# Will this change to a Trainium2 kernel pass its check?

The kernel runs 3 model parts in a row (ditl, santa, persimmon) on the 8 cores of one Trainium2 chip. It is written with Tile and Bass and kept as a source tree under src/, which a build step joins into one file. The check builds it, runs it in the instruction-level simulator with the race detector on, and compares the outputs with a reference. The source before the change passes.

## The change

~~~diff
--- a/src/persimmon/layer.py
+++ b/src/persimmon/layer.py
@@ -17,9 +17,11 @@
     weights.values(env, js)
 def load_output(env):
     weights.out(env)
+def level(env):
+    m = env.santa
+    return lambda s: ln.level(env, env.persimmon, s, (m.ya, m.yb), m.pairs32)
 def norm(env):
-    m = env.santa
-    ln.run(env, env.persimmon, (m.ya, m.yb), m.pairs32)
+    ln.run(env, env.persimmon)
 def share(env, cc, slot, slot2):
     m, ys = env.persimmon, (env.santa.ya, env.santa.yb)
     exchange.from_core_7(env, cc, slot, m.hs[:], lambda r: m.h[:])
@@ -31,9 +33,10 @@
     out.base(env, env.persimmon)
 def score(env):
     def step(s, t):
-        if t == 0:
+        if t == 1:
             turns.place(env, env.persimmon, s)
-        scores.part(env, env.persimmon, s, t)
+        for j in ((), (0,), (1, 2))[t]:
+            scores.part(env, env.persimmon, s, j)
     return step
 def maxima(env):
     softmax.maxima(env, env.persimmon)
--- a/src/persimmon/ln.py
+++ b/src/persimmon/ln.py
@@ -2,12 +2,16 @@
 from src.common.section import section
 from src.common.types import ADD, BF16, MUL
 from src.persimmon import config as cfg
-def run(env, m, x, pairs):
+def level(env, m, s, x, pairs):
+    nc, c = env.nc, env.consts
+    norm.square(nc, s, m.work, 2)
+    norm.level(nc, s, m.xn[:], [part[:] for part in x], m.work, 2, cfg.EPS, c.minus_half, m.power, pairs, env.arena.bank(1))
+    s.free(s.pe, pairs)
+    s.free(s.dve, *x, m.xn, m.work, m.power, *env.arena.banks(0))
+    s.free(s.pool, m.power, c.minus_half)
+def run(env, m):
     nc, c, a = env.nc, env.consts, env.arena
     with section(env, "c_ln") as s:
-        norm.square(nc, s, m.work, 2)
-        norm.level(nc, s, m.xn[:], [part[:] for part in x], m.work, 2, cfg.EPS, c.minus_half, m.power, pairs, a.bank(1))
-        nc.tensor.wait_ge(s.dve.sem, s.dve.n)
         ps = a.bank(0).bitcast(BF16)[:, 0 : 16 * 48]
         for k in range(cfg.KT):
             for lo in (0, 64):
@@ -19,7 +23,6 @@
         n = s.dve.up(nc.vector.tensor_tensor(out=t, in0=ps.rearrange("p (k t) -> p k t", k=16), in1=wide(0), op=MUL))
         nc.vector.wait_ge(s.dve.sem, n)
         s.dve.up(nc.vector.tensor_tensor(out=m.h[:], in0=t, in1=wide(1), op=ADD))
-        s.free(s.pe, m.xn, c.ident, pairs)
-        s.free(s.dve, *x, m.xn, m.work, m.t, m.h, m.gb, m.power, *a.banks(0))
-        s.free(s.pool, m.power, c.minus_half)
+        s.free(s.pe, m.xn, c.ident)
+        s.free(s.dve, m.t, m.h, m.gb, *a.banks(0))
 
--- a/src/santa/layer.py
+++ b/src/santa/layer.py
@@ -33,17 +33,19 @@
         out.load(env, m)
         persimmon.load(env)
         env.stream.behind(m.xt, m.kv)
-        weights.up(env, range(4))
         persimmon_weights.keys(env)
+        weights.up(env, (0, 1))
         warm.up(env, 24, 3)
         qkv.later(env, m)
         attention.run(env, m, out.Products(env, m, 1, (1, 3)))
         for i in range(4):
             give(cc, 3, m, 1, i)
+    env.stream.behind(*(getattr(m, f"po1{n}") for n in range(4)))
+    weights.up(env, (2, 3))
     at = {name: env.pack_b.at[name][0] for name in env.pack_b.at}
     env.b_up, gains = at["b_up"], (at["g_m"], at["b_m"])
-    landing = [getattr(m, f"zo0{n}")[:] for n in range(4)] + [m.h2s1[:], m.h2s0[:]]
-    with tc.collective(replica_groups=ALL, shared_outs=landing, sems=4) as cc:
+    landing = [getattr(m, f"zo0{n}")[:] for n in range(4)] + [m.h2s1[:], m.h2s0[:], env.y0_all[:, :, :]]
+    with tc.collective(replica_groups=ALL, shared_outs=landing, sems=5) as cc:
         rest, one, two = out.Products(env, m, 0, (1, 3, 6, 7)), ln.Second(env, m, 1, c.power3), ln.Second(env, m, 0, c.power4)
         out.products(env, rest, 3, 1)
         give(cc, 0, m, 0, 0)
@@ -69,6 +71,7 @@
         out.sums(env, m, 0, 0, x, 1)
         ffn.up(env, m, 1, 1, env.b_up)
         env.stream.pause()
+        ditl.finish(env, cc, 4)
         with section(env, "b_ln2b", 0) as s:
             out.add(env, m, s, 0, 1, x)
             two.spread(s)
@@ -96,14 +99,12 @@
         env.nc.sync.dma_start(out=env.outs[1][384 * g : 384 * g + 384, cols].rearrange("(r i) f -> r i f", i=48), in_=env.y1[g][nb])
 def block_1(env):
     tc, m, stream = env.tc, env.santa, env.stream
-    landing = [m.z0[:], m.z1[:], m.z2[:], m.z3[:], env.y1[1][0:2], env.y0_all[:, :, :]]
-    with tc.collective(replica_groups=ALL, shared_outs=landing, sems=7) as cc:
+    landing = [m.z0[:], m.z1[:], m.z2[:], m.z3[:], env.y1[1][0:2]]
+    with tc.collective(replica_groups=ALL, shared_outs=landing, sems=6) as cc:
         for nb in range(4):
             down(env, cc, nb, 1, nb)
             stream.pause()
-            if nb == 0:
-                ditl.finish(env, cc, 6)
-            else:
+            if nb:
                 persimmon.load_projection(env, nb - 1)
             if nb > 1:
                 add_up(env, cc, 2 + nb, 1, nb - 2, nb % 2)
@@ -119,7 +120,7 @@
         stream.pause()
         persimmon.load_values(env, (0,))
         add_up(env, cc, 2, 1, 3, 0, 7)
-        ffn.up(env, m, 0, 2, env.b_up)
+        ffn.up(env, m, 0, 2, env.b_up, persimmon.level(env))
         stream.pause()
         persimmon.norm(env)
         persimmon.share(env, cc, 0, 5)
~~~

## Review

The diff moves ditl.finish and the landing entry env.y0_all into an earlier collective, and it also moves the weights.up loads and the first half of the persimmon norm. This look, from the hunks in src/santa/layer.py, asks in what order the sections, streams and calls stand around those hunks before the change.

~~~text
$ cat -n src/santa/layer.py | sed -n '1,80p'
1	from src.common import exchange, warm
2	from src.common.section import section
3	from src.common.types import ALL
4	from src.ditl import layer as ditl
5	from src.persimmon import layer as persimmon
6	from src.persimmon import weights as persimmon_weights
7	from src.santa import attention, ffn, fold, ln, out, plan, qkv, weights
8	def load(env):
9	    env.santa = env.arena.table("b", plan.TABLE)
10	    env.pack_b = fold.load(env, env.santa)
11	    out.build(env, env.santa)
12	def early(env):
13	    nc, m = env.nc, env.santa
14	    env.pack_b.turn(nc, env.arena.bank(3), env.consts.ident)
15	    fold.bias(env, m)
16	    weights.out(env)
17	def give(cc, slot, m, g, i):
18	    nb = out.ORDER[i]
19	    zs = [getattr(m, f"zo{g}{n}")[:] for n in out.ORDER[i - 1 : i + 1]] if i % 2 else None
20	    exchange.scatter(cc, slot + i // 2, getattr(m, f"zo{g}{nb}")[:], getattr(m, f"po{g}{nb}")[:], "R (S i) t f -> S (R i) t f", i=16, wait=i % 2 == 1, acquire=zs)
21	def attention_half(env):
22	    tc, m, x, c = env.tc, env.santa, env.ditl.y, env.consts
23	    landing = [m.xs0[:], m.xs1[:], m.kvs[:]] + [getattr(m, f"zo1{n}")[:] for n in range(4)]
24	    with tc.collective(replica_groups=ALL, shared_outs=landing, sems=5) as cc:
25	        warm.up(env, 2, 7)
26	        ln.first(env, m, x)
27	        exchange.gather(cc, 0, m.xs1[:], m.xt[:, 1], "R p k i -> S p R k i")
28	        env.pack_b.out(env.nc, m.cols[:], "b_q", "b_m")
29	        fold.bias_out(env, m)
30	        qkv.keys_values(env, m)
31	        exchange.gather(cc, 1, m.kvs[:], m.kv[:], "R p k t -> S p R k t")
32	        exchange.gather(cc, 2, m.xs0[:], m.xt[:, 0], "R p k i -> S p R k i")
33	        out.load(env, m)
34	        persimmon.load(env)
35	        env.stream.behind(m.xt, m.kv)
36	        weights.up(env, range(4))
37	        persimmon_weights.keys(env)
38	        warm.up(env, 24, 3)
39	        qkv.later(env, m)
40	        attention.run(env, m, out.Products(env, m, 1, (1, 3)))
41	        for i in range(4):
42	            give(cc, 3, m, 1, i)
43	    at = {name: env.pack_b.at[name][0] for name in env.pack_b.at}
44	    env.b_up, gains = at["b_up"], (at["g_m"], at["b_m"])
45	    landing = [getattr(m, f"zo0{n}")[:] for n in range(4)] + [m.h2s1[:], m.h2s0[:]]
46	    with tc.collective(replica_groups=ALL, shared_outs=landing, sems=4) as cc:
47	        rest, one, two = out.Products(env, m, 0, (1, 3, 6, 7)), ln.Second(env, m, 1, c.power3), ln.Second(env, m, 0, c.power4)
48	        out.products(env, rest, 3, 1)
49	        give(cc, 0, m, 0, 0)
50	        out.sums(env, m, 1, 0, x, 0)
51	        out.products(env, rest, 3, 1)
52	        give(cc, 0, m, 0, 1)
53	        with section(env, "b_ln2", 0) as s:
54	            out.add(env, m, s, 1, 1, x)
55	            one.spread(s)
56	            one.level(s, lambda: rest.run(s, 2, dve=False))
57	            env.nc.tensor.wait_ge(s.dve.sem, s.dve.n)
58	            one.turn(s, gains)
59	        give(cc, 0, m, 0, 2)
60	        give(cc, 0, m, 0, 3)
61	        exchange.gather(cc, 2, m.h2s1[:], m.h21[:], "R p k i -> S p R k i")
62	        env.stream.behind(m.h21)
63	        weights.down(env)
64	        persimmon.coefficients(env)
65	        persimmon.turn_keys(env, range(12), 0)
66	        out.add_bias(env, m, 1)
67	        ffn.up(env, m, 1, 0, env.b_up)
68	        env.stream.pause()
69	        out.sums(env, m, 0, 0, x, 1)
70	        ffn.up(env, m, 1, 1, env.b_up)
71	        env.stream.pause()
72	        with section(env, "b_ln2b", 0) as s:
73	            out.add(env, m, s, 0, 1, x)
74	            two.spread(s)
75	        ffn.up(env, m, 1, 2, env.b_up, two.level)
76	        env.stream.pause()
77	        with section(env, "b_ln2c", 1) as s:
78	            two.turn(s, gains)
79	        exchange.gather(cc, 3, m.h2s0[:], m.h20[:], "R p k i -> S p R k i")
80	        ffn.up(env, m, 1, 3, env.b_up)
~~~

The lines gave the order: weights.up(range(4)) stood before attention.run, and ditl.finish now comes after the second ffn.up at line 70. This look, from the names weights.up, stream.behind and ditl.finish, asks where these are defined and used, and who else touches y0_all and po1.

~~~text
$ grep -rnE 'po1|po\{|y0_all|def finish|stream\.|\"w_?up|wu[0-9]|def up|def level|pairs32|\"(ya|yb|xn|work|power)\"|power[0-9]?\b.*(tile|alloc|table)' src
src/ditl/layer.py:47:        env.stream.behind(m.xt)
src/ditl/layer.py:66:    env.stream.behind(m.mix0, m.mix1)
src/ditl/layer.py:73:def finish(env, cc, slot):
src/ditl/layer.py:75:    exchange.to_core_0(env, cc, slot, [env.y0_all[r] for r in range(8)], m.y[:], env.y0_all[:, :, :])
src/ditl/layer.py:81:            env.nc.sync.dma_start(out=rows.rearrange("i r f -> r i f"), in_=env.y0_all[:, p : p + n, :])
src/ditl/plan.py:6:    "xn": ([128, 1024], BF16, A + 6 * KB),
src/ditl/plan.py:7:    "work": ([128, 64], F32, A + 8 * KB),
src/ditl/mod.py:20:    nc, c, n, w = env.nc, env.consts, TILES[part], env.stream.get(f"a_mod{part}")
src/ditl/weights.py:4:    env.stream.load(f"a_mod{part}", [128, cols.stop - cols.start], lambda t: [(t[:], env.ins["ditl_w_mod"][:, cols])], slot=(0, 6)[part])
src/ditl/weights.py:7:        env.stream.load(f"a_{name}{j}", [128, 4, 1024], lambda t, j=j: [(t[:], tiled(env.ins[f"ditl_w_{name}"], 4 * j, 4))], slot=slots[j])
src/ditl/weights.py:9:    env.stream.load("a_qkv", [128, 3, 8, 128], lambda t: [(t[:, i], env.ins[f"ditl_w_{n}"].rearrange("(p k) c -> p k c", k=8)) for i, n in enumerate("qkv")], slot=2)
src/ditl/weights.py:12:def up(env, js):
src/ditl/weights.py:15:        env.stream.load(f"a_up{j}", [128, 8, 512], lambda t, part=part: [(t[:], tiled(env.ins["ditl_w_up"], 0, 8, part))], slot=(10, 11, 0, 1, 2, 3, 4, 5)[j])
src/ditl/ffn.py:8:def up(env, m):
src/ditl/ffn.py:13:            ps, w, hid = a.bank(4 + j % 4), env.stream.get(f"a_up{j}"), hidden(m)[j // 2]
src/ditl/ffn.py:37:            w = env.stream.get(f"a_down{k // 4}")
src/ditl/ffn.py:46:                s.free(s.pe, env.stream.get(f"a_down{k // 4}"))
src/ditl/ffn.py:53:        s.free(s.pe, *hidden(m), m.brow, c.ones, *(env.stream.get(f"a_down{j}") for j in (6, 7)))
src/ditl/qkv.py:15:    nc, a, c, w = env.nc, env.arena, env.consts, env.stream.get("a_qkv")
src/ditl/out.py:16:    ws = [env.stream.get(f"a_o{j}") for j in range(2)]
src/common/norm.py:25:def level(nc, s, out, x, w, groups, eps, minus_half, power, pairs, bank, idle=lambda: None):
src/common/warm.py:11:def up(env, n, bank, which=0):
src/common/section.py:6:    def up(self, inst, by=1):
src/common/env.py:8:        self.y0_all = self.nc.dram_tensor("y0_all", [8, 128, 1024], BF16)
src/santa/layer.py:20:    exchange.scatter(cc, slot + i // 2, getattr(m, f"zo{g}{nb}")[:], getattr(m, f"po{g}{nb}")[:], "R (S i) t f -> S (R i) t f", i=16, wait=i % 2 == 1, acquire=zs)
src/santa/layer.py:35:        env.stream.behind(m.xt, m.kv)
src/santa/layer.py:62:        env.stream.behind(m.h21)
src/santa/layer.py:68:        env.stream.pause()
src/santa/layer.py:71:        env.stream.pause()
src/santa/layer.py:76:        env.stream.pause()
src/santa/layer.py:81:        env.stream.pause()
src/santa/layer.py:99:    landing = [m.z0[:], m.z1[:], m.z2[:], m.z3[:], env.y1[1][0:2], env.y0_all[:, :, :]]
src/santa/layer.py:103:            stream.pause()
src/santa/layer.py:115:        stream.pause()
src/santa/layer.py:119:        stream.pause()
src/santa/layer.py:123:        stream.pause()
src/santa/layer.py:127:        stream.pause()
src/santa/layer.py:129:        stream.pause()
src/santa/layer.py:133:        stream.pause()
src/santa/layer.py:140:        stream.pause()
(84 lines in all)
~~~

ditl.finish at src/ditl/layer.py:73-75 sends m.y to y0_all with exchange.to_core_0; the po1 tiles appear as exchange sources at src/santa/layer.py:20. The printed lines did not show where stream.behind is defined. From the many env.stream calls, this look asks what behind, load and pause do in the stream class, likely in src/common/stream.py.

~~~text
$ cat -n src/common/stream.py | sed -n '1,60p'
1	from src.common.types import BF16, KB
2	SLOT = 8 * KB
3	SLOTS = 12
4	RING = 104 * KB
5	CACHE = 80 * KB
6	class Stream:
7	    def __init__(self, env):
8	        self.env, self.loads = env, {}
9	        self.sems = [env.tc.alloc_semaphore(f"slot{i}") for i in range(SLOTS + 3)]
10	        self.gate, self.held = env.tc.alloc_semaphore("gate"), 0
11	        self.paused = env.tc.alloc_semaphore("paused")
12	    def behind(self, *sources):
13	        sp = self.env.nc.sync
14	        with self.env.tc.tile_critical(name="behind", done={(self.paused, 1): [t[:] for t in sources]}):
15	            sp.clobber_nop([sp.lower_ap(t[:]) for t in sources])
16	            sp.nop().then_inc(self.paused, 1)
17	    def pause(self):
18	        self.held += 1
19	        with self.env.tc.tile_critical(name="pause", done={(self.paused, 1): []}):
20	            self.env.nc.sync.wait_ge(self.gate, self.held)
21	            self.env.nc.sync.nop().then_inc(self.paused, 1)
22	    def close(self):
23	        self.behind(*{t.name: t for t in self.loads.values()}.values())
24	    def go(self, engine):
25	        engine.nop().then_inc(self.gate, 1)
26	    def load(self, name, shape, srcs, slot):
27	        at = RING + slot * SLOT if slot < SLOTS else CACHE + (slot - SLOTS) * SLOT
28	        t = self.env.arena.place(f"w_{name}", shape, BF16, at)
29	        parts, done, sem = srcs(t), {}, self.sems[slot]
30	        with self.env.tc.tile_critical(name=f"load_{name}", done=done):
31	            for view, src in parts:
32	                self.env.nc.sync.dma_start(out=view, in_=src).then_inc(sem, 16)
33	            done[(sem, 16 * len(parts))] = [t[:]]
34	        self.loads[name] = t
35	        return t
36	    def get(self, name):
37	        return self.loads[name]
~~~

stream.behind makes the SP queue clobber the named tiles in a critical and count paused; load places a tile whose slot is below 12 at a ring slot (line 27: 104 KB plus slot times 8 KB). Whether po1 is source or destination was not shown. From exchange.scatter and to_core_0, this look asks how each orders its sends, waits and acquisitions in src/common/exchange.py.

~~~text
$ cat -n src/common/exchange.py | sed -n '1,60p'
1	from contextlib import contextmanager
2	from concourse import mybir
3	from concourse.replica_groups import get_cc_xor_peer_info
4	from src.common.types import CORES
5	class Due:
6	    total = {}
7	def _land(cc, slot, inc, wait, acquire, sources=()):
8	    key = (id(cc), slot)
9	    Due.total[key] = Due.total.get(key, 0) + inc
10	    if wait:
11	        cc.wait_inc(cc.sems[slot], Due.total.pop(key), acquire=acquire if isinstance(acquire, list) else [acquire], acquire_for_writing=list(sources))
12	def gather(cc, slot, dst, src, pattern, wait=True, acquire=None):
13	    inc = cc.remote_dma_broadcast_einops(dst, src, remote_sem=cc.sems[slot], repeat=pattern)
14	    _land(cc, slot, inc, wait, dst if acquire is None else acquire)
15	def scatter(cc, slot, dst, src, pattern, wait=True, acquire=None, **sizes):
16	    inc = cc.remote_dma_broadcast_einops(dst, src, remote_sem=cc.sems[slot], rearrange=pattern, sizes=sizes or None)
17	    _land(cc, slot, inc, wait, dst if acquire is None else acquire)
18	def to_core_0(env, cc, slot, dst, src, whole):
19	    for arm in env.tc.SwitchCoreId([mybir.EngineType.Pool], n=128):
20	        rank = arm.logical % CORES
21	        peers = [get_cc_xor_peer_info(arm.logical - rank + r, r, node_id_4=arm.node_id_4) for r in range(CORES)]
22	        to = peers[rank]
23	        cc.remote_dma(dst[rank], src, remote_sem=cc.sems[slot], pid=to.peer_pid, routing_id=to.peer_routing_id, dma_engine_mask=to.peer_dma_mask)
24	        if rank == 0:
25	            cc.wait_inc(cc.sems[slot], sum(p.peer_dma_mask.bit_count() for p in peers), acquire=[whole])
26	def from_core_7(env, cc, slot, dst, src):
27	    for arm in env.tc.SwitchCoreId([mybir.EngineType.Pool], n=128):
28	        rank = arm.logical % CORES
29	        peers = [get_cc_xor_peer_info(arm.logical - rank + 7, 7 ^ r, node_id_4=arm.node_id_4) for r in range(CORES)]
30	        for r, to in enumerate(peers if rank == 7 else ()):
31	            cc.remote_dma(dst, src(r), remote_sem=cc.sems[slot], pid=to.peer_pid, routing_id=to.peer_routing_id, dma_engine_mask=to.peer_dma_mask)
32	        cc.wait_inc(cc.sems[slot], peers[rank].peer_dma_mask.bit_count(), acquire=[dst])
33	@contextmanager
34	def on_core_0(env):
35	    with env.tc.If(env.pid == 0):
36	        yield
~~~

exchange.scatter reads po1 as the source and lands in zo1; to_core_0 runs on Pool, every rank sends, and the wait_inc in that arm is only under rank 0 (line 24). ffn.up now receives persimmon.level and level takes arena.bank(1). From the ffn.up calls in the diff, this look asks where its callback runs and which banks and weight tiles it uses.

~~~text
$ cat -n src/santa/ffn.py | sed -n '1,62p'
1	from src.common.groups import Groups
2	from src.common.section import section
3	from src.common.types import ACT, ADD
4	from src.santa import config as cfg
5	def gelu(env, m, s, g, n, bank, bias):
6	    out = getattr(m, f"hid{g}{n // 2}")[:, n % 2, :].rearrange("p (t s i) -> p s t i", t=3, s=8)
7	    return env.nc.scalar.activation(out, bank[:, 0:384].rearrange("p (s t i) -> p s t i", s=8, t=3), ACT.Gelu_apprx_tanh, bias=m.cols[:, bias + n : bias + n + 1])
8	def up(env, m, g, part, bias, between=None):
9	    nc, a, h2s = env.nc, env.arena, (m.h2s0, m.h2s1)[g]
10	    ws = [env.stream.get(f"b_up{j}") for j in range(4)]
11	    with section(env, f"b_up{g}{part}", part % 2) as s:
12	        groups = Groups(env, s, (4, 5))
13	        for n in (2 * part, 2 * part + 1):
14	            def matmuls(bank):
15	                for k in range(cfg.KT):
16	                    last = nc.tensor.matmul(bank[:, 0:384], ws[k // 4][:, k % 4, n * 128 : (n + 1) * 128], h2s[:, :, k, :], start=k == 0, stop=k == cfg.KT - 1)
17	                return last
18	            groups.run(matmuls, (nc.scalar, s.act, lambda bank: [gelu(env, m, s, g, n, bank, bias)]))
19	            s.free(s.act, a.psum[4 + n % 2])
20	            if between and n % 2 == 0:
21	                between(s)
22	        if g == 0 and part == 3:
23	            nc.scalar.preload_act_table(ACT.Exp)
24	        env.stream.go(nc.tensor)
25	        s.free(s.pe, h2s, *ws)
26	        s.free(s.act, getattr(m, f"hid{g}{part}"), m.cols)
27	def down(env, m, g, nb, between=None):
28	    nc, a, hids = env.nc, env.arena, [getattr(m, f"hid{g}{i}") for i in range(4)]
29	    part = getattr(m, f"part{g}{nb % (4, 3)[g]}")
30	    ws = [env.stream.get(f"b_down{j}") for j in range(4)]
31	    with section(env, f"b_down{g}{nb}", nb % 2) as s:
32	        groups = Groups(env, s, (6, 7) if nb % 2 == 0 else (7, 6))
33	        for t in range(3):
34	            def matmuls(bank):
35	                for k in range(cfg.HID):
36	                    last = nc.tensor.matmul(bank, hids[k // 2][:, k % 2, t * 128 : (t + 1) * 128], ws[k // 2][:, k % 2, nb * 512 : (nb + 1) * 512], start=k == 0, stop=k == cfg.HID - 1)
37	                return last
38	            groups.run(matmuls, (nc.scalar, s.act, lambda bank: [nc.scalar.copy(part[:, t, :], bank)]))
39	            if between:
40	                between(s, t)
41	            s.free(s.act, a.psum[groups.banks[t % 2]])
42	        env.stream.go(nc.tensor)
43	        s.free(s.pe, *hids, *ws)
44	        s.free(s.act, part)
45	    return part
46	def add_up(env, m, g, nb, which, b, stats=None):
47	    nc, a, fold, rows = env.nc, env.arena, env.consts.fold, slice(64 * (nb // 2), 64 * (nb // 2) + 48)
48	    z, ps, cols = getattr(m, f"z{nb}"), env.arena.bank(b), slice(nb % 2 * 512, nb % 2 * 512 + 512)
49	    y, x1 = (m.ya, m.yb)[nb % 2], (m.x10, m.x11)[g]
50	    with section(env, f"b_sum{g}{nb}", which) as s:
51	        for t in range(3):
52	            last = nc.tensor.matmul(ps[rows], fold[:, t, :], z[:, t, :], start=t == 0, stop=t == 2)
53	        if g == 0 and nb == 3:
54	            env.stream.go(nc.tensor)
55	        nc.vector.wait_ge(s.pe.sem, s.pe.up(last))
56	        n = s.dve.up(nc.vector.tensor_tensor(out=y[rows], in0=ps[rows], in1=x1[rows, cols], op=ADD))
57	        s.free(s.dve, *a.banks(b))
58	        if stats is not None:
59	            nc.vector.wait_ge(s.dve.sem, n)
60	            s.dve.up(nc.vector.bn_stats(out=stats[rows, 6 * (nb % 2) : 6 * (nb % 2) + 6], in_=y[rows]))
61	            s.free(s.dve, stats)
62	        s.free(s.pe, z, fold)
~~~

ffn.up runs groups in banks 4 and 5, calls between(s) after the first group at lines 20-21, and names semaphore set part % 2, so persimmon.level runs in set 0. How set counts, clears and frees work was not shown. From the section call in the diff, this look asks how src/common/section.py builds semaphores, waits and done lists.

~~~text
$ cat -n src/common/section.py | sed -n '1,60p'
1	from contextlib import contextmanager
2	ENGINES = ("pe", "act", "dve", "pool", "sp")
3	class Count:
4	    def __init__(self, sem):
5	        self.sem, self.n = sem, 0
6	    def up(self, inst, by=1):
7	        inst.then_inc(self.sem, by)
8	        self.n += by
9	        return self.n
10	class Section:
11	    def __init__(self, sems, done):
12	        self.done = done
13	        for name, sem in zip(ENGINES, sems):
14	            setattr(self, name, Count(sem))
15	    def free(self, count, *tensors, at=None):
16	        self.done.setdefault((count.sem, count.n if at is None else at), []).extend(t[:] for t in tensors)
17	@contextmanager
18	def section(env, name, which=0):
19	    done = {}
20	    s = Section(env.sems[which], done)
21	    with env.tc.tile_critical(name=name, done=done):
22	        yield s
23	        for e in ENGINES:
24	            c = getattr(s, e)
25	            if c.n:
26	                done.setdefault((c.sem, c.n), [])
~~~

Section counts start at zero per critical, and free records the count at its call, so a release in level depends on which instructions have bumped each count by then. From norm.square and norm.level in the diff, this look asks which engine writes and reads work, xn, power, pairs and bank 1, and which counts rise in src/common/norm.py.

~~~text
$ cat -n src/common/norm.py | sed -n '1,70p'
1	from src.common.types import ADD, BF16, MUL, POW, SUB
2	def stats(nc, s, x, work, i):
3	    return s.dve.up(nc.vector.bn_stats(out=work[:, 6 * i : 6 * i + 6], in_=x))
4	def normalise(nc, s, out, x, work, groups, eps, minus_half, power, rows=slice(0, 128), idle=lambda count, n: None):
5	    w, at, v, r = work[rows], 6 * groups, power[rows, 0:1], power[rows, 1:2]
6	    nc.vector.wait_ge(s.dve.sem, s.dve.n)
7	    idle(s.dve, 2)
8	    n = s.dve.up(nc.vector.bn_aggr(out=w[:, at : at + 2], in_=w[:, :at]))
9	    nc.vector.wait_ge(s.dve.sem, n)
10	    n = s.dve.up(nc.vector.tensor_scalar(out=v, in0=w[:, at + 1 : at + 2], scalar1=eps, scalar2=None, op0=ADD))
11	    idle(s.dve, 4)
12	    nc.gpsimd.wait_ge(s.dve.sem, n)
13	    n = s.pool.up(nc.gpsimd.tensor_tensor(out=r, in0=v, in1=minus_half[rows], op=POW))
14	    idle(s.pool, 2)
15	    nc.vector.wait_ge(s.pool.sem, n)
16	    return [s.dve.up(nc.vector.tensor_scalar(out=out[:, i * 512 : (i + 1) * 512], in0=part, scalar1=w[:, at : at + 1], scalar2=r, op0=SUB, op1=MUL))
17	            for i, part in enumerate(x)]
18	def square(nc, s, w, groups):
19	    at = 6 * groups
20	    nc.vector.wait_ge(s.dve.sem, s.dve.n)
21	    n = s.dve.up(nc.vector.bn_aggr(out=w[:, at : at + 2], in_=w[:, :at]))
22	    nc.vector.wait_ge(s.dve.sem, n)
23	    m, v = w[:, at : at + 1], w[:, at + 1 : at + 2]
24	    s.dve.up(nc.vector.scalar_tensor_tensor(out=v, in0=m, scalar=m, in1=v, op0=MUL, op1=ADD))
25	def level(nc, s, out, x, w, groups, eps, minus_half, power, pairs, bank, idle=lambda: None):
26	    at, v, r, acts = 6 * groups, power[:, 0:1], power[:, 1:2], s.act.n
27	    mean, mean2, neg = (w[:, at + i : at + i + 1] for i in (2, 3, 4))
28	    nc.tensor.wait_ge(s.dve.sem, s.dve.n)
29	    n = s.pe.up(nc.tensor.matmul(bank[:, 0:2], pairs[:], w[:, at : at + 2], start=True, stop=True))
30	    nc.vector.wait_ge(s.pe.sem, n)
31	    step = lambda inst: nc.vector.wait_ge(s.dve.sem, s.dve.up(inst))
32	    step(nc.vector.tensor_copy(w[:, at + 2 : at + 4], bank[:, 0:2]))
33	    idle()
34	    step(nc.vector.scalar_tensor_tensor(out=neg, in0=mean, scalar=mean, in1=mean2, op0=MUL, op1=SUB))
35	    n = s.dve.up(nc.vector.tensor_scalar(out=v, in0=neg, scalar1=-1.0, scalar2=eps, op0=MUL, op1=ADD))
36	    nc.gpsimd.wait_ge(s.dve.sem, n)
37	    n = s.pool.up(nc.gpsimd.tensor_tensor(out=r, in0=v, in1=minus_half[:], op=POW))
38	    idle()
39	    nc.vector.wait_ge(s.pool.sem, n)
40	    nc.vector.wait_ge(s.act.sem, acts)
41	    for i, part in enumerate(x):
42	        s.dve.up(nc.vector.tensor_scalar(out=out[:, i * 512 : (i + 1) * 512], in0=part, scalar1=mean, scalar2=r, op0=SUB, op1=MUL))
43	    idle()
44	def chunks(x):
45	    return [x[:, i : i + 512] for i in range(0, x.shape[1], 512)]
46	def places(env, first, n):
47	    return [(env.arena.bank(first + 2 * (k // 8) + (k % 8 > 4)).bitcast(BF16)[:, at * 128 : (at + 1) * 128]) for k in range(n) for at in ((k % 8) % 5,)]
48	def turn(nc, s, banks, cols, ident, ready):
49	    for k, (dst, src) in enumerate(zip(banks, cols)):
50	        if k % 4 == 0:
51	            nc.tensor.wait_ge(s.dve.sem, ready[k // 4])
52	        last = nc.tensor.transpose(dst, src, ident)
53	        if k % 8 in (4, 7):
54	            yield s.pe.up(last)
~~~

norm.level has PE wait on DVE, DVE on PE, and Pool on DVE, all inside one section, and counts pe, dve and pool before the frees in the diff. From the last hunk in src/santa/layer.py, this look asks which cc slots, pauses, scores and norms stand before and after persimmon.level and persimmon.norm in block_0.

~~~text
$ cat -n src/santa/layer.py | sed -n '80,150p'
80	        ffn.up(env, m, 1, 3, env.b_up)
81	        env.stream.pause()
82	        out.add_bias(env, m, 0)
83	def down(env, cc, slot, g, nb, between=None, then=None):
84	    m = env.santa
85	    part = ffn.down(env, m, g, nb, between)
86	    if then:
87	        then(env)
88	    exchange.scatter(cc, slot, getattr(m, f"z{nb}")[:], part[:], "R (S i) t f -> S (R i) t f", i=16)
89	def add_up(env, cc, slot, g, nb, which, b=None):
90	    m, dst = env.santa, env.y1[g][nb]
91	    y = ffn.add_up(env, m, g, nb, which, 4 + nb % 2 if b is None else b, env.persimmon.work if g else None)
92	    exchange.to_core_0(env, cc, slot, [dst[r] for r in range(8)], y, dst)
93	def store(env, g, nb):
94	    cols = slice(nb * 512, (nb + 1) * 512)
95	    with exchange.on_core_0(env):
96	        env.nc.sync.dma_start(out=env.outs[1][384 * g : 384 * g + 384, cols].rearrange("(r i) f -> r i f", i=48), in_=env.y1[g][nb])
97	def block_1(env):
98	    tc, m, stream = env.tc, env.santa, env.stream
99	    landing = [m.z0[:], m.z1[:], m.z2[:], m.z3[:], env.y1[1][0:2], env.y0_all[:, :, :]]
100	    with tc.collective(replica_groups=ALL, shared_outs=landing, sems=7) as cc:
101	        for nb in range(4):
102	            down(env, cc, nb, 1, nb)
103	            stream.pause()
104	            if nb == 0:
105	                ditl.finish(env, cc, 6)
106	            else:
107	                persimmon.load_projection(env, nb - 1)
108	            if nb > 1:
109	                add_up(env, cc, 2 + nb, 1, nb - 2, nb % 2)
110	                ditl.store(env, (2 * nb - 4,))
111	def block_0(env):
112	    tc, m, c, stream = env.tc, env.santa, env.persimmon, env.stream
113	    with tc.collective(replica_groups=ALL, shared_outs=[c.hs[:], c.xr[:], env.y1[1][2:4], m.z0[:], m.z1[:]], sems=6) as cc:
114	        ffn.up(env, m, 0, 0, env.b_up)
115	        stream.pause()
116	        ditl.store(env, (1, 3))
117	        add_up(env, cc, 1, 1, 2, 1, 6)
118	        ffn.up(env, m, 0, 1, env.b_up)
119	        stream.pause()
120	        persimmon.load_values(env, (0,))
121	        add_up(env, cc, 2, 1, 3, 0, 7)
122	        ffn.up(env, m, 0, 2, env.b_up)
123	        stream.pause()
124	        persimmon.norm(env)
125	        persimmon.share(env, cc, 0, 5)
126	        ffn.up(env, m, 0, 3, env.b_up)
127	        stream.pause()
128	        down(env, cc, 3, 0, 0, persimmon.project(env), persimmon.rotate)
129	        stream.pause()
130	        store(env, 1, 0)
131	        persimmon.load_values(env, (1, 2))
132	        down(env, cc, 4, 0, 1, persimmon.score(env))
133	        stream.pause()
134	        persimmon.load_output(env)
135	        store(env, 1, 1)
136	        store(env, 1, 2)
137	        persimmon.maxima(env)
138	    with tc.collective(replica_groups=ALL, shared_outs=[c.mixes[:], c.ys[:], m.z2[:], m.z3[:], env.y1[0][:, :, :, :]], sems=8) as cc:
139	        down(env, cc, 2, 0, 2, persimmon.exponents(env))
140	        stream.pause()
141	        store(env, 1, 3)
142	        add_up(env, cc, 4, 0, 0, 1)
143	        store(env, 0, 0)
144	        down(env, cc, 3, 0, 3, persimmon.weigh(env))
145	        stream.pause()
146	        persimmon.weigh_rest(env)
147	        persimmon.mix(env, cc, 0)
148	        add_up(env, cc, 5, 0, 1, 0)
149	        add_up(env, cc, 6, 0, 2, 1)
150	        add_up(env, cc, 7, 0, 3, 0)
~~~

In block_1, slot 6 belongs to ditl.finish, and add_up uses 2+nb, so dropping the seventh semaphore leaves slots 0 to 5. In block_0, add_up at line 121 writes work before ffn.up part 2, and score runs in down(0,1) with bank order (7, 6). From scores.part in the diff: which banks, waits and counts depend on t?

~~~text
$ cat -n src/persimmon/scores.py | sed -n '1,50p'
1	from src.common.types import ADD, AX, MUL
2	def part(env, m, s, j):
3	    nc, c, a = env.nc, env.consts, env.arena
4	    kr, bank = env.stream.get(f"c_k{j}"), a.bank(j)
5	    for g in range(8):
6	        for k in range(4):
7	            at = (4 * g + k) * 16
8	            last = nc.tensor.matmul(bank[:, at : at + 16], kr[:, g, k * 128 : (k + 1) * 128], m.qm[:, 8 * j + g].rearrange("p k n -> p (k n)"), start=True, stop=True)
9	    nc.vector.wait_ge(s.pe.sem, s.pe.up(last))
10	    s.free(s.pe, kr)
11	    sel = m.sel[:, 64 * j : 64 * j + 64, :]
12	    n = s.dve.up(nc.vector.tensor_tensor(out=sel, in0=bank.rearrange("p (k n) -> p k n", n=8), in1=c.eight[:].unsqueeze(1).broadcast_to([128, 64, 8]), op=MUL))
13	    nc.vector.wait_ge(s.dve.sem, n)
14	    s.dve.up(nc.vector.tensor_reduce(out=m.s9[:, 8 * j : 8 * j + 8, 0:8], in_=sel.rearrange("p (g k) n -> p g k n", g=8), axis=AX, op=ADD))
15	    if j == 2:
16	        s.free(s.pe, m.qm)
17	        s.free(s.dve, m.sel, m.s9, m.qm, c.eight, *a.banks(0, 2))
18	        s.free(s.act, m.qm)
~~~

scores.part has no PE wait on qm of its own; it uses banks 0 to 2 by j, and the releases under j == 2 still come last. The diff moves turns.place to t == 1. This look, from that name, asks which engines place uses and whether it makes PE wait before the parts read qm.

~~~text
$ grep -rnE '^' src/persimmon/turns.py
grep: src/persimmon/turns.py: No such file or directory
~~~

The path src/persimmon/turns.py does not exist, so whether place makes PE wait stays open. This look, from turns.place, qm, po1, weights.up, finish and arena.banks in the diff, asks where place and banks are defined, where po1 is placed and which slots the weight loads take.

~~~text
$ grep -rnE 'turns\b|def place|\bqm\b|def banks?\b|psum =|"po1|po1\{|po\{|load\(f"(b_up|c_k)|def finish|m\.power|"xn"' src
src/ditl/layer.py:73:def finish(env, cc, slot):
src/ditl/plan.py:6:    "xn": ([128, 1024], BF16, A + 6 * KB),
src/common/norm.py:46:def places(env, first, n):
src/common/arena.py:11:        self.psum = [pairs[0], pairs[0], pairs[1], pairs[1], *(nc.alloc_psum_tensor(f"bank{i}", [P, 1, BANK], F32) for i in range(4, 8))]
src/common/arena.py:12:    def place(self, name, shape, dtype, at):
src/common/arena.py:23:    def bank(self, i, n=1):
src/common/arena.py:25:    def banks(self, *which):
src/santa/layer.py:20:    exchange.scatter(cc, slot + i // 2, getattr(m, f"zo{g}{nb}")[:], getattr(m, f"po{g}{nb}")[:], "R (S i) t f -> S (R i) t f", i=16, wait=i % 2 == 1, acquire=zs)
src/santa/plan.py:15:    "xn": ([128, 1024], BF16, A + 6 * KB),
src/santa/plan.py:35:    **{f"po1{i}": ([128, 3, 512], BF16, SLOTS[5 + i // 2] + i % 2 * 3 * KB) for i in range(4)},
src/santa/attention.py:51:    def finish(self, i):
src/santa/weights.py:10:        env.stream.load(f"b_up{j}", [128, 4, 1024], lambda t, j=j: [(t[:], tiled(env.ins["santa_w_up"], 4 * j, 4))], slot=j)
src/santa/out.py:25:            bank, part = self.env.arena.bank(b), getattr(m, f"po{g}{nb}")
src/persimmon/layer.py:3:from src.persimmon import rotate as turns
src/persimmon/layer.py:30:    turns.run(env, env.persimmon)
src/persimmon/layer.py:35:            turns.place(env, env.persimmon, s)
src/persimmon/layer.py:56:def finish(env):
src/persimmon/values.py:30:def finish(env, m):
src/persimmon/plan.py:5:    "xn": ([128, 1024], BF16, A + 34 * KB),
src/persimmon/plan.py:26:    "qm": ([128, 24, 2, 8], BF16, T + 4096),
src/persimmon/ln.py:9:        norm.level(nc, s, m.xn[:], [part[:] for part in x], m.work, 2, cfg.EPS, c.minus_half, m.power, pairs, a.bank(1))
src/persimmon/ln.py:23:        s.free(s.dve, *x, m.xn, m.work, m.t, m.h, m.gb, m.power, *a.banks(0))
src/persimmon/ln.py:24:        s.free(s.pool, m.power, c.minus_half)
src/persimmon/weights.py:4:        env.stream.load(f"c_k{j}", [128, 8, 512], lambda t, j=j: [(t[:], w[:, 8 * j : 8 * j + 8, :])], slot=12 + j)
src/persimmon/scores.py:8:            last = nc.tensor.matmul(bank[:, at : at + 16], kr[:, g, k * 128 : (k + 1) * 128], m.qm[:, 8 * j + g].rearrange("p k n -> p (k n)"), start=True, stop=True)
src/persimmon/scores.py:16:        s.free(s.pe, m.qm)
src/persimmon/scores.py:17:        s.free(s.dve, m.sel, m.s9, m.qm, c.eight, *a.banks(0, 2))
src/persimmon/scores.py:18:        s.free(s.act, m.qm)
src/persimmon/prepare.py:17:    nc.gpsimd.memset(m.qm[:], 0.0)
src/persimmon/rotate.py:33:def place(env, m, s):
src/persimmon/rotate.py:43:        out = m.qm[rows, :, i, :].rearrange("p g (b h) -> p g b h", b=2)
src/build.py:117:            outer += [x for x in (*(y.annotation for y in args), getattr(n, "returns", None)) if x]
src/build.py:181:    def place(name):
~~~

The last output put turns.place at src/persimmon/rotate.py:33, po1 in slots 5 and 6, b_up in slots 0 to 3 and c_k in slots 12 to 14; psum 0 and 1 are one pair. It did not show place's waits or the body of banks. From that line, does place order PE after the writes to qm?

~~~text
$ cat -n src/persimmon/rotate.py | sed -n '1,60p'
1	from src.common.section import section
2	from src.common.types import ADD, AX, BF16, MUL, POW
3	from src.persimmon import config as cfg
4	def run(env, m):
5	    nc, c, n = env.nc, env.consts, cfg.ROPE
6	    v, rot, t2 = m.qkv[:], m.rot[:], m.t2[:]
7	    coef = lambda t, w: t[:].unsqueeze(2).broadcast_to([48, 2, 4, w])
8	    dve, tt = lambda s, inst: nc.vector.wait_ge(s.dve.sem, s.dve.up(inst)), nc.vector.tensor_tensor
9	    ss, r, dot = m.ss[:, 0:8], m.ss[:, 8:16], m.ss[:, 16:20]
10	    by_head = lambda ap: ap.rearrange("p i h d -> p (i h) d")
11	    with section(env, "c_rotate") as s:
12	        dve(s, tt(out=t2, in0=v, in1=v, op=MUL))
13	        dve(s, nc.vector.tensor_reduce(out=ss, in_=by_head(t2), axis=AX, op=ADD))
14	        k = s.dve.up(nc.vector.tensor_scalar(out=ss, in0=ss, scalar1=1.0 / cfg.DH, scalar2=cfg.EPS, op0=MUL, op1=ADD))
15	        nc.gpsimd.wait_ge(s.dve.sem, k)
16	        s.pool.up(nc.gpsimd.tensor_tensor(out=r, in0=ss, in1=c.minus_half[0:48].broadcast_to([48, 8]), op=POW))
17	        s.dve.up(tt(out=rot, in0=v, in1=coef(m.cf, 64), op=MUL))
18	        s.dve.up(tt(out=t2[:, :, :, 0:n], in0=v[:, :, :, n : 2 * n], in1=coef(m.sf, 2 * n)[:, :, :, 0:n], op=MUL))
19	        dve(s, tt(out=t2[:, :, :, n : 2 * n], in0=v[:, :, :, 0:n], in1=coef(m.sf, 2 * n)[:, :, :, n : 2 * n], op=MUL))
20	        dve(s, tt(out=rot[:, :, :, 0 : 2 * n], in0=rot[:, :, :, 0 : 2 * n], in1=t2[:, :, :, 0 : 2 * n], op=ADD))
21	        nc.vector.wait_ge(s.pool.sem, s.pool.n)
22	        q4 = rot[:, 0].unsqueeze(2).broadcast_to([48, 4, 2, 64])
23	        s.dve.up(tt(out=m.qd[:], in0=q4, in1=r[:, 0:4].unsqueeze(2).unsqueeze(3).broadcast_to([48, 4, 2, 64]), op=MUL))
24	        dve(s, tt(out=t2[:, 0], in0=rot[:, 0], in1=rot[:, 1], op=MUL))
25	        dve(s, nc.vector.tensor_reduce(out=dot, in_=t2[:, 0], axis=AX, op=ADD))
26	        dve(s, tt(out=dot, in0=dot, in1=r[:, 0:4], op=MUL))
27	        dve(s, tt(out=dot, in0=dot, in1=r[:, 4:8], op=MUL))
28	        shape = [48, 2, 4, 16]
29	        wide = c.parity[:].unsqueeze(2).unsqueeze(3).broadcast_to(shape)
30	        s.dve.up(tt(out=m.newc[:], in0=dot.unsqueeze(1).unsqueeze(3).broadcast_to(shape), in1=wide, op=MUL))
31	        s.free(s.dve, m.qkv, m.rot, m.t2, m.ss, m.qd, m.newc, m.cf, m.sf, c.parity)
32	        s.free(s.pool, m.ss, c.minus_half)
33	def place(env, m, s):
34	    nc, c, a = env.nc, env.consts, env.arena
35	    t, ps = a.bank(0).bitcast(BF16)[:, 0:192].rearrange("p (h b) -> p h b", h=4), a.bank(2)[:, 0:24]
36	    for h in range(4):
37	        last = nc.tensor.transpose(t[:, h, :], m.qd[:, h].rearrange("p a d -> p (a d)"), c.ident[0:48, 0:48])
38	    k = s.pe.up(last)
39	    k2 = s.pe.up(nc.tensor.matmul(ps, m.newc[:].rearrange("p b h s -> p (b h s)"), c.pairs[:], start=True, stop=True))
40	    for i, (eng, up, copy) in enumerate(((nc.vector, s.dve, nc.vector.tensor_copy), (nc.scalar, s.act, nc.scalar.copy))):
41	        rows = slice(64 * i, 64 * i + 64)
42	        eng.wait_ge(s.pe.sem, k)
43	        out = m.qm[rows, :, i, :].rearrange("p g (b h) -> p g b h", b=2)
44	        up.up(copy(out, t[rows].rearrange("p h (g b) -> p g b h", b=2)))
45	    placed = (s.dve.n, s.act.n)
46	    nc.vector.wait_ge(s.pe.sem, k2)
47	    s.dve.up(nc.vector.tensor_copy(m.s9[:, :, 8], ps))
48	    s.free(s.pe, m.qd, m.newc, c.ident, c.pairs)
49	    nc.tensor.wait_ge(s.dve.sem, s.dve.n)
50	    nc.tensor.wait_ge(s.act.sem, placed[1])
~~~

src/persimmon/rotate.py:49-50 answers the question: PE waits for the DVE and ACT copies at the end of place, so the parts read finished qm. Still unread are Groups, the rest of ln.run, the collective's entry and exit, and Tile's reset of section semaphores. Does the check agree that the moved work stays ordered?

## Verdict

1. The change delays b_up2 and b_up3 until po1 has been sent, moves ditl.finish one collective earlier, runs the persimmon levelling inside ffn.up(0,2), and shifts turns.place and score parts 0 and 1 by one step, while part 2 stays at t == 2.
2. Loads: behind makes SP clobber po1, whose source sends are issued earlier (layer.py:41-42). b_up lies in slots 0-3, po1 in 5-6, c_k in 12-14. b_up2 and b_up3 were already live across attention, so no new overlap follows. The gate is needed at the first pause, after both loads.
3. y0_all: every rank sends before rank 0 waits (exchange.py:23-25). Slot 4 is new in a collective that used 0-3; block_1 keeps 0-5.
4. Levelling: ffn.up uses banks 4 and 5, levelling bank 1, which psum pairs with 0 (arena.py:11). norm.py:28-42 orders PE, DVE and Pool by counts. The dropped PE wait on xn is replaced by the release of xn at the final DVE count, which c_ln must wait for as a reader; Tile likely inserts it.
5. Scores: place ends with PE waiting for DVE and ACT (rotate.py:49-50), before part 0 writes bank 0 and part 2 writes bank 2. Part 2 still releases last.
6. Weightiest risk: set 0 is reused by b_up02 and c_ln with DVE counts. b_ln2b followed by b_up12 has that shape, which does not close it; Tile's reset is unread, as are Groups and the collective's exit. These stay open but likely hold.

Forecast: passes.

## The check

~~~text
tile_stack_ditl_santa_persimmon.py: 50 modules, 1997 lines
Relative error of output 0 in the simulator: 2.409e-03
Relative error of output 1 in the simulator: 4.862e-03
Relative error of output 2 in the simulator: 5.115e-03
1 passed
~~~

## What the pass rests on

The check passed with relative errors below 6e-03, so the moved work stays ordered, though it does not show by which wait. The diff removed PE's own wait and left the release of xn in level. This look asks where tile_critical in the library says what a done entry makes later readers wait for.

~~~text
$ grep -rnE 'def tile_critical|done\b.*(dict|sem|AP)|class .*Critical|done=|unlisted|not covered' lib/concourse/tile.py
(nothing)
~~~

The result did not show where tile_critical treats done, because lib/concourse/tile.py gave no match for those forms. From the name tile_critical in src/common/section.py:21, this look asks in which library file or docs page that call and its done argument are described.

~~~text
$ grep -rnE tile_critical docs
(library or docs, not printed)
~~~

The search pointed to docs/trainium-docs/programming-models/02-tile.md lines 118 to 140 for critical sections and done. This look asks there what a done key of semaphore and count releases.

~~~text
$ cat -n docs/trainium-docs/programming-models/02-tile.md | sed -n '114,165p'
(library or docs, not printed)
~~~

In ln.level, xn and the pair that holds bank 0 are released at the same final DVE count, and the PE transposes in c_ln use both. This look asks how docs describe the race detector.

~~~text
$ grep -rnE 'RaceCondition|SemaphoreRace|[Rr]ace detector|vector clock|happens.before' docs
(library or docs, not printed)
~~~

The body of ln.run, whose first PE writes go to bank 0, was seen in the diff with gaps. From persimmon.norm, this look asks whether another line orders PE after DVE before the transposes of xn.

~~~text
$ cat -n src/persimmon/ln.py | sed -n '1,40p'
1	from src.common import norm
2	from src.common.section import section
3	from src.common.types import ADD, BF16, MUL
4	from src.persimmon import config as cfg
5	def level(env, m, s, x, pairs):
6	    nc, c = env.nc, env.consts
7	    norm.square(nc, s, m.work, 2)
8	    norm.level(nc, s, m.xn[:], [part[:] for part in x], m.work, 2, cfg.EPS, c.minus_half, m.power, pairs, env.arena.bank(1))
9	    s.free(s.pe, pairs)
10	    s.free(s.dve, *x, m.xn, m.work, m.power, *env.arena.banks(0))
11	    s.free(s.pool, m.power, c.minus_half)
12	def run(env, m):
13	    nc, c, a = env.nc, env.consts, env.arena
14	    with section(env, "c_ln") as s:
15	        ps = a.bank(0).bitcast(BF16)[:, 0 : 16 * 48]
16	        for k in range(cfg.KT):
17	            for lo in (0, 64):
18	                rows = slice(lo, lo + 48)
19	                last = nc.tensor.transpose(ps[lo : lo + 64, k * 48 : (k + 1) * 48], m.xn[rows, k:1024:16], c.ident[rows, rows])
20	        nc.vector.wait_ge(s.pe.sem, s.pe.up(last))
21	        wide = lambda i: m.gb[:, i, :].unsqueeze(2).broadcast_to([128, 16, 48])
22	        t = m.t[:].rearrange("p (k t) -> p k t", k=16)
23	        n = s.dve.up(nc.vector.tensor_tensor(out=t, in0=ps.rearrange("p (k t) -> p k t", k=16), in1=wide(0), op=MUL))
24	        nc.vector.wait_ge(s.dve.sem, n)
25	        s.dve.up(nc.vector.tensor_tensor(out=m.h[:], in0=t, in1=wide(1), op=ADD))
26	        s.free(s.pe, m.xn, c.ident)
27	        s.free(s.dve, m.t, m.h, m.gb, *a.banks(0))
~~~

src/persimmon/ln.py:12-19 showed no PE wait before the transposes of xn. So xn's release count at line 10 carries the order, with bank 0 listed at the same count. Does an earlier count for both, true for the banks but early for xn, fail?

The release of xn at the final DVE count in ln.level replaces the PE wait that the change removed. It guards both xn writes at src/common/norm.py:41-42 against the transposes at src/persimmon/ln.py:19. Two counts earlier, neither write is covered. The pair of banks 0 and 1 moves to the same count, since its later release would also hold PE; DVE's last read of bank 1 (norm.py:32) comes before that count. PE could then read xn unordered with DVE, which should be a data race.

~~~diff
--- a/src/persimmon/ln.py
+++ b/src/persimmon/ln.py
@@ -7,7 +7,8 @@
     norm.square(nc, s, m.work, 2)
     norm.level(nc, s, m.xn[:], [part[:] for part in x], m.work, 2, cfg.EPS, c.minus_half, m.power, pairs, env.arena.bank(1))
     s.free(s.pe, pairs)
-    s.free(s.dve, *x, m.xn, m.work, m.power, *env.arena.banks(0))
+    s.free(s.dve, m.xn, *env.arena.banks(0), at=s.dve.n - 2)
+    s.free(s.dve, *x, m.work, m.power)
     s.free(s.pool, m.power, c.minus_half)
 def run(env, m):
     nc, c, a = env.nc, env.consts, env.arena
~~~

The build should pass, and the race detector should stop the run with a RaceCondition between the DVE writes of the persimmon xn and the PE transposes in c_ln.

~~~text
tile_stack_ditl_santa_persimmon.py: 50 modules, 1998 lines
E   concourse.bass_interp.WorkerRaceCondition: Worker process crashed during simulation: 1 (exit code 1), 2 (exit code 1), 3 (exit code 1), 4 (exit code 1), 5 (exit code 1), 6 (exit code 1), 7 (exit code 1), 8 (exit code 1)
E   Worker 1 raised bass_rust.RaceCondition: Single-core race (core 0)
E   WRITE(timed_kernel/c_xn_2098) without proper synchronization with prior op READ(timed_kernel/c_xn_2098) which is PE instruction #1755, but this WRITE is only synchronized with PE instructions through #1738.
E   Prior Instruction I-4543 :  PE Matmult wait:S[dve0]>=145 out=[dt.bfloat16@pair0_set:[[2048, 64], [1, 48]]] in=[dt.bfloat16@timed_kernel/const_ident_184_set:[[128, 48], [1, 48]], dt.bfloat16@timed_kernel/c_xn_2098_set:[[1024, 48], [16, 64]]] start_tensor_calc=True stop_tensor_calc=True is_transpose=True tile_size=(64, 64) tile_position=(0, 0)  layer=timed_kernel
E   Current Instruction I-4508 : DVE TensorScalarPtr wait:S[pe0]>=135 out=[dt.bfloat16@timed_kernel/c_xn_2098_set:[[1024, 128], [1, 512]]] in=[dt.bfloat16@timed_kernel/b_ya_1399_set:[[512, 128], [1, 512]], dt.float32@timed_kernel/c_work_2130_set+14:[[32, 128], [1, 1]], dt.float32@timed_kernel/c_power_2131_set+1:[[2, 128], [1, 1]]] op0=AluOpType.subtract reverse0=False op1=AluOpType.mult reverse1=False apply_transpose=False is_tensor_scalar_addr=False is_scalar_tensor_tensor=False is_tensor_tensor_scan=False negate_second_output=False  update:S[dve0]++1 layer=timed_kernel
E   Prior READ AP: PhysicalAccessPattern(ap=[[1024, 48], [16, 64]], offset=0, dtype=dt.bfloat16, dynamic_ap_info=None, memref='timed_kernel/c_xn_2098', memsetref='timed_kernel/c_xn_2098_set', shape_register=None, bass_ap=None)
E   Current WRITE AP: PhysicalAccessPattern(ap=[[1024, 128], [1, 512]], offset=0, dtype=dt.bfloat16, dynamic_ap_info=None, memref='timed_kernel/c_xn_2098', memsetref='timed_kernel/c_xn_2098_set', shape_register=None, bass_ap=None)
E   Shadow view of prior READ:2431
E   Shadow view of current WRITE:128
E   Prior Instruction Traceback:
E     File "test_sim_stack_ditl_santa_persimmon.py", line 1161, in test_tile_stack_ditl_santa_persimmon
E       _rtest()
E     File "test_sim_stack_ditl_santa_persimmon.py", line 867, in test_tile_stack_ditl_santa_persimmon
E       _ret = tile_stack_ditl_santa_persimmon_kernel(tc, ins, outs)
E     File "src/main.py:24, in tile_stack_ditl_santa_persimmon_kernel
E       schedule__run(env)
E     File "src/schedule.py:10, in schedule__run
E       santa_layer__block_0(env)
E     File "src/santa/layer.py:125, in santa_layer__block_0
E       persimmon_layer__norm(env)
E     File "src/persimmon/layer.py:24, in persimmon_layer__norm
E       persimmon_ln__run(env, env.persimmon)
E     File "src/persimmon/ln.py:20, in persimmon_ln__run
E       last = nc.tensor.transpose(ps[lo : lo + 64, k * 48 : (k + 1) * 48], m.xn[rows, k:1024:16], c.ident[rows, rows])
E   Current Instruction Traceback:
E     File "test_sim_stack_ditl_santa_persimmon.py", line 1161, in test_tile_stack_ditl_santa_persimmon
E       _rtest()
E     File "test_sim_stack_ditl_santa_persimmon.py", line 867, in test_tile_stack_ditl_santa_persimmon
E       _ret = tile_stack_ditl_santa_persimmon_kernel(tc, ins, outs)
E     File "src/main.py:24, in tile_stack_ditl_santa_persimmon_kernel
E       schedule__run(env)
E     File "src/schedule.py:10, in schedule__run
E       santa_layer__block_0(env)
E     File "src/santa/layer.py:123, in santa_layer__block_0
E       santa_ffn__up(env, m, 0, 2, env.b_up, persimmon_layer__level(env))
E     File "src/santa/ffn.py:21, in santa_ffn__up
E       between(s)
E     File "src/persimmon/layer.py:22, in <lambda>
E       return lambda s: persimmon_ln__level(env, env.persimmon, s, (m.ya, m.yb), m.pairs32)
E     File "src/persimmon/ln.py:8, in persimmon_ln__level
...
E     File "src/common/norm.py:42, in common_norm__level
E       s.dve.up(nc.vector.tensor_scalar(out=out[:, i * 512 : (i + 1) * 512], in0=part, scalar1=mean, scalar2=r, op0=common_types__SUB, op1=common_types__MUL))
E   caused by RuntimeError: in instruction I-4508: OpDebugInfo(OpDebugInfoData { op_name: None, tensorizer_id: None, filename: Some("tile_stack_ditl_santa_persimmon.py"), lineno: Some(642), bass_funcname: Some("common_norm__level"), kernel_name: Some("test_tile_stack_ditl_santa_persimmon:timed_kernel"), 
E   (The other workers' errors are in this exception's `raised`, and on stderr.)
1 failed
~~~

## Why

In the changed kernel, DVE writes xn inside ffn.up(0,2) and PE transposes it in section c_ln, without the explicit PE wait that the change removed. Line 10 of src/persimmon/ln.py releases xn and the pair of banks 0 and 1 at the DVE count reached after both writes, and this kernel passed. With both releases two counts earlier, the race detector raised RaceCondition between a transpose's read of xn and DVE's write at src/common/norm.py:42. That patch moved both releases, so it does not show whether either one at the later count would suffice. No run isolates the moved loads, y0_all or scores. To carry away: the transposes held with an explicit PE wait, or with both releases, at the DVE count after both xn writes, and raced with both releases two counts earlier.

Read before the verdict: src/santa/layer.py:1-80, src/common/stream.py:1-60, src/common/exchange.py:1-60, src/santa/ffn.py:1-62, src/common/section.py:1-60, src/common/norm.py:1-70, src/santa/layer.py:80-150, src/persimmon/scores.py:1-50, src/persimmon/rotate.py:1-60.
